# Will this change to a Trainium2 kernel pass its check?

The kernel runs 3 model parts in a row (tinyllama, hgrn, minicpm2) on the 8 cores of one Trainium2 chip. It is written with Tile and Bass and kept as a source tree under src/, which a build step joins into one file. The check builds it, runs it in the instruction-level simulator with the race detector on, and compares the outputs with a reference. The source before the change passes.

## The change

~~~diff
--- a/src/common/stream.py
+++ b/src/common/stream.py
@@ -1,6 +1,6 @@
 from concourse import mybir
 from src.common.ctx import BF16
-RING = 3
+RING = 6
 class Load:
     def __init__(self, name, first, last, pieces, aside=False):
         self.name, self.first, self.last, self.pieces, self.aside = name, first, last, pieces, aside
--- a/src/hgrn/plan.py
+++ b/src/hgrn/plan.py
@@ -29,7 +29,7 @@
     Load("wg2", "proj", "gatesB", by_ktiles(KT, 640, 2, lambda ins: [(0, ins["hgrn_w_f"]), (256, ins["hgrn_w_u"]), (448, ins["hgrn_w_y"])])),
     Load("wp2", "proj", "mix", rows_192("hgrn_w_o_own")),
     Load("wgu2", "downB", "proj3", _gate_up),
-    Load("wd2", "gatesB", "up3", by_ktiles(4, 1536, 1, lambda ins: [(0, ins["hgrn_w_mdown"])])),
+    Load("wd2", "downB", "up3", by_ktiles(4, 1536, 1, lambda ins: [(0, ins["hgrn_w_mdown"])])),
 ]
 def join_ends(cx):
     for t in cx.stream.arrived["wg2"]:
--- a/src/minicpm2/plan.py
+++ b/src/minicpm2/plan.py
@@ -27,7 +27,7 @@
     return [(t[:], ins["minicpm2_w_down"].rearrange("(k p) n -> p k n", p=120))]
 LOADS = [
     Load("k_past", "downB", "proj2", _past("minicpm2_k_past")),
-    Load("wq3", "gatesB", "qkv3", by_ktiles(KT, 320, 4, lambda ins: [(at, ins["minicpm2_w_" + x]) for at, x in ((0, "q"), (192, "k"), (256, "v"))])),
+    Load("wq3", "tail", "qkv3", by_ktiles(KT, 320, 4, lambda ins: [(at, ins["minicpm2_w_" + x]) for at, x in ((0, "q"), (192, "k"), (256, "v"))])),
     Load("v_past", "tail", "mix", _past("minicpm2_v_past")),
     Load("wp3", "tail", "proj3", rows_192("minicpm2_w_o_own")),
     Load("wgu3", "qkv3", "up3", by_ktiles(KT, 960, 1, lambda ins: [(0, ins["minicpm2_w_gate"]), (480, ins["minicpm2_w_up"])])),
--- a/src/schedule.py
+++ b/src/schedule.py
@@ -14,10 +14,10 @@
 GROUPS = (
     ("mixA", "mixB", "xg1A", "xg1 sums A", "mixC", "xg1B", "xg1 sums B", "xg1C", "xg1 sums C"),
     (
-        "part1A", "y0gA", "y0g sums A", "part1B", "part1C", "y0gB", "y0g sums B", "zA", "y0gC", "y0g sums C", "zB", "zT",
-        "xg2A", "xg2 sums A", "xg2T", "xg2 sums T", "xg2B", "xg2 sums B", "zD", "part2T", "part2A", "x3",
+        "part1A", "y0gA", "y0g sums A", "part1B", "part1C", "y0gB", "y0g sums B", "zA", "y0gC", "y0g sums C", "xg2A",
+        "xg2 sums A", "zB", "zT", "xg2T", "xg2 sums T", "xg2B", "xg2 sums B", "zD", "part2T", "part2A", "x3",
     ),
-    ("y0", "xg2D", "xg2 sums D", "m", "part2B", "x4", "part2D", "y1AB", "y2", "y1C"),
+    ("xg2D", "xg2 sums D", "m", "y0", "x4", "part2B", "part2D", "y2", "y1AB", "y1C"),
 )
 UP, DOWN = (6, 0, 1, 2), (3, 4, 5)
 ORDERED = {getattr(mybir.EngineType, e) for e in ("PE", "Activation", "DVE", "Pool", "SP")}
@@ -35,15 +35,17 @@
         with tc.manual_schedule(engines=ORDERED):
             start(cx)
             tinyllama(cx)
-            minicpm2(cx, *hgrn(cx))
+            minicpm2(cx, hgrn(cx))
             cx.exchange.finish()
 def start(cx):
     consts.warm(cx)
     consts.identity(cx, "ident", BF16)
     consts.identity(cx, "ident32", F32)
     inputs.load(cx)
-    cx.stream.feed("vec_rows", "wo1", "x_own", "own_rows", "bias_o")
-    cx.stream.feed("wgu1", count=5)
+    cx.stream.feed("vec_rows", "wo1")
+    cx.stream.feed("wgu1", count=4)
+    cx.stream.feed("x_own", "own_rows", "bias_o")
+    cx.stream.feed("wgu1", count=3)
     cx.exchange = Exchange(cx, [[(name, EXCHANGES[name]) for name in group] for group in GROUPS])
 def tinyllama(cx):
     consts.build(cx)
@@ -55,7 +57,7 @@
     gates.prepare(cx)
     a, b, c = (project1.run(cx, chunk, n) for n, chunk in enumerate(ALL))
     cx.stream.hold(some(a, 1))
-    cx.stream.feed("wgu1", count=3)
+    cx.stream.feed("wgu1", count=2)
     go(a, woven)
     some(b, 3)
     up, scale = mlp1.up_by_rows(cx, A, (3, 4, 5)), mlp1.row(cx, A)
@@ -64,26 +66,26 @@
     go(b)
     some(up, 6)
     some(scale, 1)
-    some(c, 3)
+    some(up, 3)
     go(scale)
+    scale = mlp1.row(cx, B)
     some(up, 2)
-    go(c)
-    scale = mlp1.row(cx, B)
-    some(up, 3)
     some(scale, 1)
     some(up, 2)
     go(scale, up)
     up, scale = mlp1.up(cx, B, UP), mlp1.row(cx, C)
     some(up, 1)
+    some(c, 3)
+    some(up, 1)
+    go(c, up)
     some(scale, 1)
-    some(up, 1)
-    go(scale, up, mlp1.down(cx, A, DOWN))
+    go(mlp1.down(cx, A, DOWN), scale)
     up, summed = mlp1.up(cx, C, UP), finish1.reduce(cx, A, 3)
     some(up, 2)
     cx.stream.hold(some(up, 1))
     go(summed)
 def hgrn(cx):
-    cx.stream.feed("k_past", "wgu2")
+    cx.stream.feed("k_past", "wgu2", "wd2")
     p2.join_ends(cx)
     go(mlp1.down(cx, B, DOWN), mlp1.down(cx, C, DOWN))
     gated, summed, turning = gates.run(cx, A, (6, 0, 1, 2, 4)), finish1.reduce(cx, B, 5), cache.turn(cx, (3, 5))
@@ -92,56 +94,46 @@
     go(gated, summed)
     some(turning, 2)
     go(scan.run(cx, A, [A]), finish1.reduce(cx, C, 3))
-    some(turning, 8)
-    gated = gates.run(cx, B, (6, 0, 1, 2, 4))
-    cx.stream.hold(some(gated, 1))
-    cx.stream.feed("wd2", "wq3")
-    go(gated)
-    a, b = project2.run(cx, A, A, 3), project2.run(cx, B, B, 4)
-    gated = gates.run(cx, C, (5, 6, 0, 1, 2))
-    some(a, 1)
-    some(gated, 1)
-    go(scan.run(cx, B, [B]), gated)
-    sent = scan.run(cx, C, [TAIL, BODY])
+    some(turning, 5)
+    a = project2.run(cx, A, A, 3)
+    some(a, 2)
+    go(gates.run(cx, B, (6, 0, 1, 2, 4)), a, scan.run(cx, B, [B]), gates.run(cx, C, (5, 6, 0, 1, 2)))
+    up, sent = mlp2.up(cx, A, (3, 4), early=1), scan.run(cx, C, [TAIL, BODY])
+    some(up, 1)
     some(sent, 1)
-    go(a)
+    scale = mlp2.row(cx, A)
+    some(scale, 1)
     qkv3.prepare(cx)
-    go(turning)
-    some(b, 1)
-    go(project2.run(cx, TAIL, C, 6), b, sent)
-    scale, up = mlp2.row(cx, A), mlp2.up(cx, A, (0, 1), early=1)
+    go(turning, scale, project2.run(cx, TAIL, C, 6), project2.run(cx, B, B, 5), up, sent)
+    few, down, scale = mlp2.few(cx, TAIL, (0, 1)), mlp2.down(cx, A, (2, 3, 4)), mlp2.row(cx, B)
+    cx.stream.hold(some(few, 1))
+    cx.stream.feed("wq3", "v_past", "wp3")
+    go(few, down)
     some(scale, 1)
+    go(finish2.reduce(cx, TAIL, TAIL, 5), scale)
+    up = mlp2.up(cx, B, (0, 1))
     some(up, 1)
-    go(scale, up)
-    few, down = mlp2.few(cx, TAIL, (2, 3)), mlp2.down(cx, A, (4, 5, 6))
-    cx.stream.hold(some(few, 1))
-    cx.stream.feed("v_past", "wp3")
-    go(few, down, finish2.reduce(cx, TAIL, TAIL, 2))
-    scale, up, stored = mlp2.row(cx, B, False), mlp2.up(cx, B, (0, 1)), finish1.store(cx, 5)
-    go(scale)
-    some(up, 1)
-    some(stored, 1)
-    return up, stored
-def minicpm2(cx, b, stored):
+    return up
+def minicpm2(cx, b):
     asking, scored, mixed = qkv3.run(cx), scores.run(cx), mix.run(cx)
     cx.stream.hold(some(asking, 1))
     cx.stream.feed("wgu3")
     go(project2.run(cx, BODY, C, 6), asking)
     some(scored, 1)
     cx.stream.feed("wd3")
-    go(b, scored, mixed, stored)
-    scale, d = mlp2.row(cx, BODY, False), mlp2.up(cx, BODY, (4, 5))
-    go(mlp2.down(cx, B, (4, 5, 6)), finish2.reduce(cx, A, A, 1), scale)
-    some(d, 1)
-    go(project3.run(cx), d, mlp2.down(cx, BODY, (4, 5, 6)), finish2.reduce(cx, B, B, 2))
-    raised, stored = mlp3.up(cx), finish2.store(cx, (A, B), 3)
+    go(b, scored, mixed)
+    scale, d, stored = mlp2.row(cx, BODY), mlp2.up(cx, BODY, (4, 5)), finish1.store(cx, 3)
+    go(scale, d)
+    some(stored, 1)
+    go(project3.run(cx), mlp2.down(cx, B, (4, 5, 6)), mlp2.down(cx, BODY, (4, 5, 6)), stored)
+    raised = mlp3.up(cx)
     some(raised, 12)
-    some(stored, 1)
-    go(raised, mlp3.down(cx))
+    go(finish2.reduce(cx, A, A, 1), raised, finish2.reduce(cx, B, B, 2), mlp3.down(cx))
     last = finish3.run(cx)
     some(last, 1)
-    go(finish2.reduce(cx, BODY, BODY, 3), stored)
-    stored = finish2.store(cx, (C,), 2)
-    some(stored, 1)
-    go(last, stored)
+    ab, d = finish2.store(cx, (A, B), 3), finish2.store(cx, (C,), 4)
+    some(ab, 1)
+    go(finish2.reduce(cx, BODY, BODY, 2))
+    some(d, 1)
+    go(last, ab, d)
 
~~~

## Review

The diff raises RING in src/common/stream.py from 3 to 6 and moves the first names of two Load entries. The question for this file: what does RING bound, how do the first and last names place a load's memory, and what do feed and hold make a transfer wait for?

~~~text
$ cat -n src/common/stream.py | sed -n '1,80p'
1	from concourse import mybir
2	from src.common.ctx import BF16
3	RING = 3
4	class Load:
5	    def __init__(self, name, first, last, pieces, aside=False):
6	        self.name, self.first, self.last, self.pieces, self.aside = name, first, last, pieces, aside
7	    def buffers(self):
8	        out = []
9	        for i, (shape, *_) in enumerate(self.pieces):
10	            size = 2
11	            for n in shape[1:]:
12	                size *= n
13	            out.append((f"{self.name}.{i}", size, self.first, self.last))
14	        return out
15	class Stream:
16	    def __init__(self, cx, loads):
17	        self.cx, self.turn, self.gate = cx, 0, None
18	        self.loads = {load.name: load for load in loads}
19	        self.arrived = {load.name: [] for load in loads}
20	        self.ring = [cx.tc.alloc_semaphore(f"weights{i}") for i in range(RING)]
21	    def feed(self, *names, count=None):
22	        for name in names:
23	            todo = self.loads[name].pieces[len(self.arrived[name]) :]
24	            for shape, fill, *prepare in todo[:count]:
25	                self._start(name, shape, fill, *prepare)
26	    def hold(self, instruction):
27	        self.gate = instruction
28	    def _start(self, name, shape, fill, prepare=None):
29	        cx, aside = self.cx, self.loads[name].aside
30	        if aside:
31	            semaphore, queue = cx.tc.alloc_semaphore(f"aside {name}{len(self.arrived[name])}"), cx.nc.scalar
32	        else:
33	            semaphore, queue = self.ring[self.turn % RING], cx.nc.sync
34	            self.turn += 1
35	        tile = cx.tile(f"{name}.{len(self.arrived[name])}", shape, BF16)
36	        parts = fill(cx.ins, tile)
37	        if prepare is not None:
38	            prepare(cx.nc, tile)
39	        with cx.tc.tile_critical(name="load", done={(semaphore, 16 * len(parts)): [tile]}):
40	            section = cx.tc.active_crit_inst
41	            for dst, src in parts:
42	                queue.dma_start(out=dst, in_=src).then_inc(semaphore, 16)
43	        if self.gate is not None and not aside:
44	            how = mybir.DependencyInfo(mybir.DependencyClass.Sync, mybir.DependencyReason.DATA)
45	            cx.tc.add_manual_dep(section, self.gate.ins.name, how, reason="weights held for an exchange")
46	            self.gate = None
47	        self.arrived[name].append(tile)
48	    def ktile(self, name, k, *more):
49	        for tile in [tile for load in (name, *more) for tile in self.arrived[load]]:
50	            if k < tile.shape[1]:
51	                return tile[:, k, :]
52	            k -= tile.shape[1]
53	        raise IndexError((name, k))
54	def by_ktiles(count, columns, chunk, parts):
55	    def piece(k, n):
56	        def fill(ins, t):
57	            out = []
58	            for at, src in parts(ins):
59	                src = src.rearrange("(kt p) n -> p kt n", p=128)[:, k : k + n]
60	                out.append((t[:, :, at : at + src.shape[2]], src))
61	            return out
62	        return [128, n, columns], fill
63	    return [piece(k, min(chunk, count - k)) for k in range(0, count, chunk)]
~~~

For a load not marked aside, Stream takes ring semaphore turn modulo RING and hangs the hold gate on the next such section only; each piece is placed by its load's first and last names. The question for src/schedule.py, from the diff's hunks: in which order do the stages run, and what do the unchanged lines around feed, hold and go do?

~~~text
$ cat -n src/schedule.py | sed -n '1,80p'
1	from concourse import bass, mybir
2	from src.common import arena, consts, matmul, vectors
3	from src.common.chunks import A, ALL, B, BODY, C, TAIL
4	from src.common.ctx import BF16, F32, Ctx
5	from src.common.exchange import Exchange
6	from src.common.stream import Stream
7	from src.common.weave import run as go, some
8	from src.tinyllama import plan as p1, inputs, qkv as qkv1, attention, project as project1, mlp as mlp1, finish as finish1
9	from src.hgrn import plan as p2, gates, scan, project as project2, mlp as mlp2, finish as finish2
10	from src.minicpm2 import plan as p3, cache, qkv as qkv3, scores, mix, project as project3, mlp as mlp3, finish as finish3
11	LOADS = vectors.LOADS + p1.LOADS + p2.LOADS + p3.LOADS
12	BUFFERS = consts.BUFFERS + p1.BUFFERS + p2.BUFFERS + p3.BUFFERS + [b for load in LOADS for b in load.buffers()]
13	EXCHANGES = p1.EXCHANGES | p2.EXCHANGES | p3.EXCHANGES
14	GROUPS = (
15	    ("mixA", "mixB", "xg1A", "xg1 sums A", "mixC", "xg1B", "xg1 sums B", "xg1C", "xg1 sums C"),
16	    (
17	        "part1A", "y0gA", "y0g sums A", "part1B", "part1C", "y0gB", "y0g sums B", "zA", "y0gC", "y0g sums C", "zB", "zT",
18	        "xg2A", "xg2 sums A", "xg2T", "xg2 sums T", "xg2B", "xg2 sums B", "zD", "part2T", "part2A", "x3",
19	    ),
20	    ("y0", "xg2D", "xg2 sums D", "m", "part2B", "x4", "part2D", "y1AB", "y2", "y1C"),
21	)
22	UP, DOWN = (6, 0, 1, 2), (3, 4, 5)
23	ORDERED = {getattr(mybir.EngineType, e) for e in ("PE", "Activation", "DVE", "Pool", "SP")}
24	def run(tc, ins, outs):
25	    places = arena.solve(BUFFERS)
26	    with tc.tile_pool(name="arena", bufs=1) as sbuf, tc.psum_pool(name="banks", bufs=1) as psum:
27	        cx = Ctx(tc, dict(ins), outs, sbuf, psum, places)
28	        owned = bass.ds((cx.pid % 6) * 256, 256)
29	        for name in ("hgrn_w_o", "minicpm2_w_o"):
30	            cx.ins[name + "_own"] = cx.ins[name][:, owned]
31	        for name in vectors.OWNED:
32	            cx.ins[name + "_own"] = cx.ins[name][owned]
33	        cx.ins["tinyllama_x_own"] = cx.ins["tinyllama_x"][:, bass.ds(cx.pid * 256, 256)]
34	        cx.stream = Stream(cx, LOADS)
35	        with tc.manual_schedule(engines=ORDERED):
36	            start(cx)
37	            tinyllama(cx)
38	            minicpm2(cx, *hgrn(cx))
39	            cx.exchange.finish()
40	def start(cx):
41	    consts.warm(cx)
42	    consts.identity(cx, "ident", BF16)
43	    consts.identity(cx, "ident32", F32)
44	    inputs.load(cx)
45	    cx.stream.feed("vec_rows", "wo1", "x_own", "own_rows", "bias_o")
46	    cx.stream.feed("wgu1", count=5)
47	    cx.exchange = Exchange(cx, [[(name, EXCHANGES[name]) for name in group] for group in GROUPS])
48	def tinyllama(cx):
49	    consts.build(cx)
50	    qkv1.prepare(cx)
51	    matmul.keep_warm(cx, 7168, 4)
52	    woven = attention.run(cx)
53	    some(woven, 1)
54	    vectors.turn(cx)
55	    gates.prepare(cx)
56	    a, b, c = (project1.run(cx, chunk, n) for n, chunk in enumerate(ALL))
57	    cx.stream.hold(some(a, 1))
58	    cx.stream.feed("wgu1", count=3)
59	    go(a, woven)
60	    some(b, 3)
61	    up, scale = mlp1.up_by_rows(cx, A, (3, 4, 5)), mlp1.row(cx, A)
62	    cx.stream.hold(some(up, 1))
63	    cx.stream.feed("wgu1", "wd1", "wg2", "wp2")
64	    go(b)
65	    some(up, 6)
66	    some(scale, 1)
67	    some(c, 3)
68	    go(scale)
69	    some(up, 2)
70	    go(c)
71	    scale = mlp1.row(cx, B)
72	    some(up, 3)
73	    some(scale, 1)
74	    some(up, 2)
75	    go(scale, up)
76	    up, scale = mlp1.up(cx, B, UP), mlp1.row(cx, C)
77	    some(up, 1)
78	    some(scale, 1)
79	    some(up, 1)
80	    go(scale, up, mlp1.down(cx, A, DOWN))
~~~

Alongside the schedule, the diff moves wd2 in src/hgrn/plan.py from first name gatesB to downB. The question for this file: which tiles does it declare with which first and last names, where do wgu2 and wd2 lie in that list, and which pieces does each have?

~~~text
$ cat -n src/hgrn/plan.py | sed -n '1,60p'
1	from src.common.chunks import A, B, BODY, TAIL
2	from src.common.ctx import BF16, F32
3	from src.common.stream import Load, by_ktiles
4	from src.hgrn.config import KT
5	BUFFERS = [
6	    ("half_bias", 8, "in", "gatesB"), ("ones_row", 256, "in", "mix"),
7	    ("row3", 512, "gatesA", "gatesB", 2), ("gate_pre", 512, "gatesA", "gatesB", 2), ("gate_tanh", 512, "gatesA", "gatesB", 2),
8	    ("keep", 512, "gatesA", "proj2", 4), ("leave", 512, "gatesA", "gatesB", 2), ("feed", 512, "gatesA", "proj2", 4),
9	    ("lift2", 512, "gatesA", "gatesB", 2), ("side2", 256, "gatesA", "proj2", 4), ("trail", 512, "gatesA", "proj2", 4),
10	    ("z", 256, "gatesA", "mix", 6), ("z_fullA", 2048, "upA", "proj2"), ("z_halfA", 2304, "upA", "proj2"),
11	    ("z_fullB", 2048, "upA", "proj2"), ("z_halfB", 2304, "upA", "proj2"), ("z_fullT", 384, "upA", "tail"), ("z_halfT", 448, "upA", "tail"),
12	    ("z_fullD", 1664, "upA", "mix"), ("z_halfD", 1888, "upA", "mix"),
13	    ("xn2", 1024, "proj2", "up3", 4), ("xg2", 512, "proj2", "mix", 4), ("xg2_allA", 4096, "upA", "tail"), ("xg2_allB", 4096, "upA", "scores"),
14	    ("xg2_allT", 768, "upA", "tail"), ("xg2_allD", 3328, "qkv3", "proj3"),
15	    ("row4", 512, "proj2", "proj3", 4), ("hid2", 1024, "proj2", "up3", 4),
16	    ("part2", 4096, "tail", "up3", 3), ("part2T", 768, "tail", "up3"),
17	    ("recv2A", 4096, "upA", "up3"), ("recv2T", 768, "upA", "qkv3"), ("recv2B", 4096, "qkv3", "up3"), ("recv2D", 3328, "qkv3", "up3"),
18	    ("y1", 1536, "proj2", "fin3"), ("landing", 4096, "qkv3", "fin3"), ("x3", 100, "proj2", "up3"), ("x3_all", 832, "upA", "qkv3"),
19	]
20	def rows_192(name):
21	    def fill(ins, t):
22	        src = ins[name]
23	        whole = src.rearrange("(c r) n -> r c n", r=192)
24	        pairs = src.rearrange("(j h r) n -> h r j n", h=2, r=192)
25	        return [(t[:, 0:8], whole[0:128]), (t[0:64, 8:12], pairs[0, 128:192]), (t[64:128, 8:12], pairs[1, 128:192])]
26	    return [([128, KT, 256], fill)]
27	_gate_up = by_ktiles(KT, 1024, 1, lambda ins: [(0, ins["hgrn_w_mgate"]), (512, ins["hgrn_w_mup"])])
28	LOADS = [
29	    Load("wg2", "proj", "gatesB", by_ktiles(KT, 640, 2, lambda ins: [(0, ins["hgrn_w_f"]), (256, ins["hgrn_w_u"]), (448, ins["hgrn_w_y"])])),
30	    Load("wp2", "proj", "mix", rows_192("hgrn_w_o_own")),
31	    Load("wgu2", "downB", "proj3", _gate_up),
32	    Load("wd2", "gatesB", "up3", by_ktiles(4, 1536, 1, lambda ins: [(0, ins["hgrn_w_mdown"])])),
33	]
34	def join_ends(cx):
35	    for t in cx.stream.arrived["wg2"]:
36	        cx.nc.scalar.copy(t[:, :, 192:256], t[:, :, 384:448])
37	def _part(c):
38	    return {
39	        "z": [("z_full", c.name, [128, 8, c.n], BF16), ("z_half", c.name, [128, 9, c.n], BF16)],
40	        "xg2": [("xg2_all", c.name, [128, 8, 2 * c.n], BF16)],
41	        "xg2 sums ": [("sums_all", "xg2" + c.name, [8, c.n], F32)],
42	        "part2": [("recv2", c.name, [128, 8, 2 * c.n], BF16)],
43	    }
44	EXCHANGES = {name + c.name: tiles for c in (A, B, TAIL, BODY) for name, tiles in _part(c).items()}
45	EXCHANGES["y1AB"] = [("dram", "y1AB", [8, 128, 512], BF16)]
46	EXCHANGES["y1C"] = [("landing", "y1C", [128, 8, 256], BF16)]
47	EXCHANGES["x3"] = [("x3_all", "", [128, 8, 50], BF16)]
~~~

src/hgrn/plan.py gives each tile a first and last name, wd2 after wgu2; src/schedule.py lines 25-27 solve those places once. The question, from arena.solve on line 25: which bytes may two tiles share, and what keeps a tile from one that overlaps it?

~~~text
$ cat -n src/common/arena.py | sed -n '1,70p'
1	import random
2	from src.common.timeline import STAGE
3	LIMIT = 207 * 1024
4	ALIGN = 32
5	TRIES = 4000
6	def solve(buffers):
7	    rows = []
8	    for name, size, first, last, *slots in buffers:
9	        step, slots = -(-size // ALIGN) * ALIGN, slots[0] if slots else 1
10	        rows.append((step * slots, name, STAGE[first], STAGE[last], step, slots))
11	    assert len({r[1] for r in rows}) == len(rows), "two buffers share a name"
12	    tops = []
13	    for seed in range(TRIES):
14	        shuffle = random.Random(seed)
15	        weight = {r[1]: r[0] * (r[3] - r[2] + 2) * shuffle.uniform(0.4, 1.0) for r in rows}
16	        places, top = _place(sorted(rows, key=lambda r: (-weight[r[1]], r[1])))
17	        if top <= LIMIT:
18	            return places
19	        tops.append(top)
20	    raise AssertionError(f"no room: {min(tops)}; needed by stage {_needed(rows)}")
21	def _place(rows):
22	    placed, places = [], {}
23	    for total, name, first, last, step, slots in rows:
24	        at = 0
25	        for low, high in sorted((o, o + t) for o, t, f, l in placed if f <= last and first <= l):
26	            if at + total <= low:
27	                break
28	            at = max(at, high)
29	        placed.append((at, total, first, last))
30	        places[name] = (at, step, slots)
31	    return places, max(o + t for o, t, _, _ in placed)
32	def _needed(rows):
33	    return {stage: sum(r[0] for r in rows if r[2] <= n <= r[3]) for stage, n in STAGE.items()}
~~~

The Ctx built on line 27 of src/schedule.py hands out tiles, and arena.solve fixes their places. The question for src/common/ctx.py: how does cx.tile turn a place into a tile, and which PSUM banks does it give out?

~~~text
$ cat -n src/common/ctx.py | sed -n '1,70p'
1	from concourse import mybir
2	BF16, F32, I32 = mybir.dt.bfloat16, mybir.dt.float32, mybir.dt.int32
3	ALU, ACT = mybir.AluOpType, mybir.ActivationFunctionType
4	BANK = 2048
5	class Ctx:
6	    def __init__(self, tc, ins, outs, sbuf, psum, places):
7	        self.tc, self.nc, self.ins, self.outs = tc, tc.nc, ins, outs
8	        self.sbuf, self.psum, self.places = sbuf, psum, places
9	        self.live, self.turns = {}, {}
10	        self.pid = self.nc.sync.partition_id()
11	    def tile(self, name, shape, dtype, chunk=""):
12	        place = name + chunk if name + chunk in self.places else name
13	        offset, step, slots = self.places[place]
14	        turn = self.turns.get(place, 0)
15	        self.turns[place] = turn + 1
16	        size = 2 if dtype == BF16 else 4
17	        for n in shape[1:]:
18	            size *= n
19	        assert size <= step, f"{name}: {size} bytes in a buffer of {step}"
20	        t = self.sbuf.tile(list(shape), dtype, offset=offset + (turn % slots) * step, name=f"{name}{turn}")
21	        self.live[name + chunk] = t
22	        return t
23	    def __getitem__(self, name):
24	        return self.live[name]
25	    def bank(self, shape, dtype, ring):
26	        turn = self.turns.get(ring, 0)
27	        self.turns[ring] = turn + 1
28	        return self.psum.tile(list(shape), dtype, offset=ring[turn % len(ring)] * BANK, name=f"bank{ring[turn % len(ring)]}")
~~~

The diff reorders the names inside GROUPS in src/schedule.py, which line 47 passes to Exchange. The question for src/common/exchange.py: what does the order in a group decide, which semaphores count each exchange, and who waits for which count?

~~~text
$ cat -n src/common/exchange.py | sed -n '1,80p'
1	from concourse import mybir
2	from concourse.replica_groups import get_cc_xor_peer_info
3	from src.common.ctx import F32
4	GROUPS = [list(range(8))]
5	ARMS = 256
6	FROM_ALL = "recv3"
7	DRAM = "dram"
8	SLOTS = 64
9	LOOSE = 6
10	ROWS = "R p f -> S p R f"
11	class Exchange:
12	    def __init__(self, cx, groups):
13	        self.cx, self.groups, self.at, self.todo, self.unread = cx, groups, -1, [], {}
14	        self._open_next()
15	    def _open_next(self):
16	        self.at += 1
17	        if self.at == len(self.groups):
18	            return
19	        cx, group = self.cx, self.groups[self.at]
20	        self.todo = [name for name, _ in group]
21	        self._settle()
22	        landing = [self._landing(*tile) for _, tiles in group for tile in tiles]
23	        slots = SLOTS if self.at == 0 else 2 * len(group)
24	        self.opening = cx.tc.collective(replica_groups=GROUPS, shared_outs=landing, sems=slots, stream=f"group{self.at % 2}")
25	        self.cc = self.opening.__enter__()
26	        self.free = list(self.cc.sems)
27	    def _landing(self, buffer, chunk, shape, dtype):
28	        cx = self.cx
29	        if buffer != DRAM:
30	            tile = cx.tile(buffer, shape, dtype, chunk)
31	            if buffer == FROM_ALL:
32	                cx.nc.gpsimd.memset(tile[:], 0.0)
33	            return tile[:]
34	        cx.live[DRAM + chunk] = cx.nc.dram_tensor(f"landing_{chunk}", list(shape), dtype)
35	        return cx[DRAM + chunk][:, :, :]
36	    def _sent(self, name):
37	        assert self.todo.pop(0) == name, name
38	        if not self.todo:
39	            self.opening.__exit__(None, None, None)
40	            self._open_next()
41	    def _settle(self, loose=LOOSE):
42	        for key in list(self.unread)[: max(len(self.unread) - loose, 0)]:
43	            cc, slot, count, sources = self.unread.pop(key)
44	            cc.wait_inc(slot, count, acquire_for_writing=sources, block_collective=True)
45	    def finish(self):
46	        self._settle(0)
47	    def hold(self, instruction):
48	        cx = self.cx
49	        gate = cx.nc.gpsimd.memset(cx.tile("tiny", [1, 1], F32)[:], 0.0)
50	        how = mybir.DependencyInfo(mybir.DependencyClass.Sync, mybir.DependencyReason.DATA)
51	        cx.tc.add_manual_dep(gate.ins, instruction.ins.name, how, reason="one exchange after the other")
52	    def send(self, name, parts, form="repeat"):
53	        assert self.todo[0] == name, (self.todo, name)
54	        self._settle()
55	        cc, arrived, read = self.cc, self.free.pop(), self.free.pop()
56	        total = 0
57	        for dst, src, pattern in parts:
58	            total += cc.remote_dma_broadcast_einops(dst, src, remote_sem=arrived, local_sem=read, **{form: pattern})
59	        cc.wait_inc(arrived, total, acquire=[dst for dst, _, _ in parts])
60	        count = len(parts) * self.cx.nc.gpsimd.remote_dma_broadcast_local_sem_inc
61	        self.unread[name] = (cc, read, count, [src for _, src, _ in parts])
62	        self._sent(name)
63	    def send_192(self, name, full, half, sent_full, sent_half):
64	        self.send(name, [(full, sent_full, ROWS), (half[0:64, 1:9], sent_half, ROWS), (half[64:128, 0:8], sent_half, ROWS)])
65	    def send_words(self, name, dst, src):
66	        self.send(name, [(dst[:].bitcast(F32), src[:].bitcast(F32), ROWS)])
67	    def send_to_rank0(self, name, dst, slot, src):
68	        assert self.todo[0] == name, (self.todo, name)
69	        cx, cc, arrived = self.cx, self.cc, self.free.pop()
70	        for arm in cx.tc.SwitchCoreId([mybir.EngineType.Pool], n=ARMS):
71	            rank = arm.logical % 8
72	            peer = _route(arm, rank, 0)
73	            for to, what in zip(slot(rank), src):
74	                cc.remote_dma(to, what, remote_sem=arrived, pid=peer.peer_pid, routing_id=peer.peer_routing_id, dma_engine_mask=peer.peer_dma_mask)
75	            if rank == 0:
76	                engines = len(src) * sum(bin(_route(arm, r, 0).peer_dma_mask).count("1") for r in range(8))
77	                cc.wait_inc(arrived, engines, acquire=[dst])
78	        self._sent(name)
79	def _route(arm, sender, receiver):
80	    return get_cc_xor_peer_info(arm.logical - arm.logical % 8 + sender, sender ^ receiver, node_id_4=arm.node_id_4)
~~~

Overlapping places come from the arena stages, cx.bank hands out one PSUM offset per ring turn, and Exchange.send asserts the order of names. The diff now lists gates B, project2 A, scan B and gates C in one go call. The question for src/hgrn/gates.py: which tiles and banks does each step allocate, and where are the yields?

~~~text
$ cat -n src/hgrn/gates.py | sed -n '1,75p'
1	from src.common import glu, matmul, norm, vectors
2	from src.common.ctx import ACT, ALU, BF16, F32
3	from src.hgrn.config import D, KT, OWNERS
4	COLUMNS = {"f0": 0, "u0": 256, "f1u1": 128, "y0": 448, "y1": 512}
5	def prepare(cx):
6	    half = cx.tile("half_bias", [128, 2], F32)
7	    cx.nc.vector.tensor_scalar(out=half[:], in0=vectors.columns(cx, "hgrn_b_f", 2), scalar1=1.5, scalar2=0.5, op0=ALU.add, op1=ALU.mult)
8	def run(cx, chunk, banks):
9	    x, n = cx["y0g_all" + chunk.name], chunk.n
10	    ktiles = [(k, x[:, k // 2, (k % 2) * n : (k % 2) * n + n]) for k in range(KT)]
11	    ps, keeps = {}, []
12	    scale = norm.gathered_row(cx, cx["sums_ally0g" + chunk.name][:OWNERS], D, "row3", (7,), chunk.name, on_pool=False)
13	    for (name, at), bank in zip(COLUMNS.items(), banks):
14	        ps[name] = cx.bank([128, n], F32, (bank,))
15	        last = matmul.accumulate(cx, [(ps[name][:], lambda k: cx.stream.ktile("wg2", k)[:, at : at + 128])], ktiles)
16	        if name == "f0":
17	            next(scale)
18	        if name == "f1u1":
19	            next(scale)
20	            row = cx["row3" + chunk.name]
21	            keeps.append(_keep_and_feed(cx, 0, ps["f0"][:], ps["u0"][:], row))
22	            keeps.append(_keep_and_feed(cx, 1, ps[name][0:64], ps[name][64:128], row))
23	        yield last
24	    sides = [cx.tile("side2", [rows, n], BF16) for rows in (128, 64)]
25	    glu.silu_scaled(cx, ps["y0"][:], row[:], sides[0][:])
26	    glu.silu_scaled(cx, ps["y1"][64:128], row[64:128], sides[1][:])
27	    cx.live["channels" + chunk.name] = [(*keep, side) for keep, side in zip(keeps, sides)]
28	def _keep_and_feed(cx, n, f, u, row):
29	    nc, (rows, tokens) = cx.nc, f.shape
30	    shape = [rows, tokens]
31	    pre, tanh = cx.tile("gate_pre", shape, F32), cx.tile("gate_tanh", shape, F32)
32	    nc.vector.tensor_tensor(out=pre[:], in0=f, in1=row[:rows], op=ALU.mult)
33	    nc.scalar.activation(out=tanh[:], in_=pre[:], func=ACT.Tanh, scale=0.5, bias=cx["half_bias"][:rows, n : n + 1])
34	    lift, feed = cx.tile("lift2", shape, F32), cx.tile("feed", shape, F32)
35	    at = u.start_partition()
36	    nc.vector.tensor_tensor(out=lift[:], in0=u, in1=row[at : at + rows], op=ALU.mult)
37	    keep, leave = cx.tile("keep", shape, F32), cx.tile("leave", shape, F32)
38	    nc.vector.tensor_scalar(out=leave[:], in0=tanh[:], scalar1=-0.5, scalar2=0.5, op0=ALU.mult, op1=ALU.add)
39	    nc.vector.tensor_scalar(out=keep[:], in0=tanh[:], scalar1=0.5, scalar2=0.5, op0=ALU.mult, op1=ALU.add)
40	    nc.vector.scalar_tensor_tensor(out=feed[:], in0=lift[:], scalar=vectors.column(cx, "hgrn_b_u", n)[:rows], in1=leave[:], op0=ALU.add, op1=ALU.mult)
41	    return keep, feed
~~~

gates.run yields once for each of its five column groups, and publishes the channels entry for its chunk on line 27 after the last yield. The question for src/common/weave.py, named by the go and some of src/schedule.py line 7: does go alternate the generators step by step, or run each to its end in turn?

~~~text
$ cat -n src/common/weave.py | sed -n '1,40p'
1	def run(*stages):
2	    for stage in stages:
3	        for _ in stage:
4	            pass
5	def some(stage, units):
6	    out = None
7	    for _ in range(units):
8	        out = next(stage, None)
9	    return out
~~~

go runs each generator to its end before the next, so only generators advanced by some stay open. In the diff mlp2.up(cx, A, (3, 4), early=1) is advanced once before go(turning, scale, ...). The question for src/hgrn/mlp.py: does that first step leave a bank unread, and what do row and few allocate?

~~~text
$ cat -n src/hgrn/mlp.py | sed -n '1,70p'
1	from src.common import glu, matmul, norm, pipeline
2	from src.common.ctx import ACT, ALU, BF16, F32
3	from src.hgrn.config import D, KT, OWNERS
4	def row(cx, whole, on_pool=True):
5	    return norm.gathered_row(cx, cx["sums_allxg2" + whole.name][:OWNERS], D, "row4", (7,), whole.name, on_pool)
6	def up(cx, part, ring, early=0):
7	    x, n = cx["xg2_all" + part.name], part.n
8	    hid = cx.tile("hid2", [128, 4, n], BF16, part.name)
9	    ktiles = [(k, x[:, k // 2, (k % 2) * n : (k % 2) * n + n]) for k in range(KT)]
10	    waiting = []
11	    for i in (0, 2):
12	        ps = cx.bank([128, 2, 2, n], F32, ring)
13	        for j in range(2):
14	            for side in range(2):
15	                at = side * 512 + (i + j) * 128
16	                last = matmul.accumulate(cx, [(ps[:, j, side], lambda k, at=at: cx.stream.ktile("wgu2", k)[:, at : at + 128])], ktiles)
17	        waiting.append((i, ps))
18	        if i >= 2 * early:
19	            for j, ps in waiting:
20	                glu.gated(cx, ps[:], cx["row4" + part.name][:], hid[:, j : j + 2, :])
21	            waiting = []
22	        yield last
23	def down(cx, part, ring):
24	    hid, n = cx["hid2" + part.name], part.n
25	    out = cx.tile("part2", [128, 8, 2, n], BF16, part.name)
26	    cx.nc.gpsimd.memset(out[:, OWNERS:], 0.0)
27	    def weights(s, m, k):
28	        at = s * 256 + m * 128
29	        return cx.stream.ktile("wd2", k)[:, at : at + 128]
30	    used = [hid, *cx.stream.arrived["wd2"]]
31	    pipeline.sums(cx, "down2", [128, 2, n], ring, OWNERS, [(k, hid[:, k, :]) for k in range(4)], weights, used, (out, lambda s: out[:, s]))
32	    yield
33	    _send(cx, part, out)
34	    yield
35	def _send(cx, part, out):
36	    recv = cx["recv2" + part.name]
37	    cx.exchange.send("part2" + part.name, [(recv[:], out[:].rearrange("p s m t -> p s (m t)"), "R p S f -> S p R f")], form="rearrange")
38	def few(cx, part, banks):
39	    nc, x, n, scale = cx.nc, cx["xg2_all" + part.name], part.n, row(cx, part)
40	    hid = cx.tile("hid2", [128, 4, n], BF16, part.name)
41	    ktiles = [(k, x[:, k // 2, (k % 2) * n : (k % 2) * n + n]) for k in range(KT)]
42	    ps = cx.bank([128, 2, 4, n], F32, (banks[0],))
43	    for tile in range(8):
44	        side, i = tile // 4, tile % 4
45	        if tile in (1, 7):
46	            next(scale)
47	        at = side * 512 + i * 128
48	        last = matmul.accumulate(cx, [(ps[:, side, i], lambda k: cx.stream.ktile("wgu2", k)[:, at : at + 128])], ktiles)
49	    by = cx["row4" + part.name][:].unsqueeze(1).to_broadcast([128, 8, n])
50	    pre, side = cx.tile("pre", [128, 2, 4, n], F32), cx.tile("side", [128, 4, n], BF16)
51	    nc.vector.tensor_tensor(out=pre[:].rearrange("p s i t -> p (s i) t"), in0=ps[:].rearrange("p s i t -> p (s i) t"), in1=by, op=ALU.mult)
52	    nc.scalar.activation(out=side[:], in_=pre[:, 0], func=ACT.Silu)
53	    nc.vector.tensor_tensor(out=hid[:], in0=side[:], in1=pre[:, 1], op=ALU.mult)
54	    yield last
55	    out = cx.tile("part2", [128, 8, 2, n], BF16, part.name)
56	    nc.gpsimd.memset(out[:, OWNERS:], 0.0)
57	    ps = cx.bank([128, OWNERS, 2, n], F32, (banks[1],))
58	    for s in range(OWNERS):
59	        for m in range(2):
60	            at = s * 256 + m * 128
61	            matmul.accumulate(cx, [(ps[:, s, m], lambda k: cx.stream.ktile("wd2", k)[:, at : at + 128])], [(k, hid[:, k, :]) for k in range(4)])
62	    nc.vector.tensor_copy(out[:, :OWNERS], ps[:])
63	    _send(cx, part, out)
64	    yield
~~~

With early=1 the first step of mlp2.up leaves its bank unread until the second step, line 18, and the first bank of ring (3, 4) is 3; row uses bank 7. cache.turn gets banks (3, 5) in src/schedule.py. The question for src/minicpm2/cache.py: how many steps does turn have, and does each take a bank from that ring?

~~~text
$ grep -rnE '.*' src/minicpm2/cache.py
1:from src.common import transpose
2:from src.common.ctx import BF16
3:from src.minicpm2.config import BLOCKS, PAIRS
4:from src.minicpm2.plan import past
5:def turn(cx, ring):
6:    nc = cx.nc
7:    kT = cx.tile("kT3", [128, PAIRS, 642], BF16)
8:    for j in range(PAIRS):
9:        ps = cx.bank([128, BLOCKS * 128], BF16, ring)
10:        for two in range(2):
11:            blocks = [(k * 128, past(cx, "k_past", 2 * j + two, k)) for k in range(BLOCKS)]
12:            transpose.to_bank(cx, ps, blocks, at=two * 64)
13:        (nc.scalar.copy if j % 2 else nc.vector.tensor_copy)(kT[:, j, 0:640], ps[:])
14:        yield
~~~

Lines 8-14 show that turn takes one bank per pair from ring (3, 5) and yields PAIRS times, so steps left after the partial advances decide whether bank 3 is taken again. The question: what is PAIRS, on which lines of src/schedule.py is turning advanced, and where do gatesB and downB stand in STAGE?

~~~text
$ grep -rnE 'PAIRS|turning|STAGE|"gatesB"|"downB"|"proj2",' src
src/minicpm2/config.py:4:KT, OWNERS, PAIRS, BLOCKS = 12, 6, 12, 5
src/minicpm2/plan.py:4:from src.minicpm2.config import BLOCKS, KT, PAIRS, SEQS
src/minicpm2/plan.py:6:    ("kT3", PAIRS * 642 * 2, "gatesA", "scores"),
src/minicpm2/plan.py:7:    ("h3", KT * 24 * 2, "qkv3", "qkv3"), ("flat3", 1280, "qkv3", "qkv3"), ("angles3", 128, "proj2", "qkv3"),
src/minicpm2/plan.py:8:    ("rot3", 1024, "qkv3", "qkv3", 3), ("turned3", 512, "qkv3", "qkv3"), ("new_v", 128, "proj2", "mix"),
src/minicpm2/plan.py:9:    ("qz", 1880, "proj2", "scores"), ("own3", 48, "proj2", "mix"), ("spread3", 48, "mix", "mix"),
src/minicpm2/plan.py:10:    ("p3", 1284, "scores", "mix"), ("pT3", 720, "mix", "mix"), ("p_new", 144, "proj2", "mix"),
src/minicpm2/plan.py:13:    ("xn3", 192, "proj3", "proj3"), ("sq3", 96, "proj3", "proj3"), ("x4", 100, "proj2", "fin3"), ("x4_all", 832, "qkv3", "fin3"),
src/minicpm2/plan.py:29:    Load("k_past", "downB", "proj2", _past("minicpm2_k_past")),
src/minicpm2/plan.py:30:    Load("wq3", "gatesB", "qkv3", by_ktiles(KT, 320, 4, lambda ins: [(at, ins["minicpm2_w_" + x]) for at, x in ((0, "q"), (192, "k"), (256, "v"))])),
src/minicpm2/cache.py:3:from src.minicpm2.config import BLOCKS, PAIRS
src/minicpm2/cache.py:7:    kT = cx.tile("kT3", [128, PAIRS, 642], BF16)
src/minicpm2/cache.py:8:    for j in range(PAIRS):
src/minicpm2/scores.py:3:from src.minicpm2.config import PAIRS, ROWS
src/minicpm2/scores.py:8:        for j in range(PAIRS):
src/minicpm2/scores.py:9:            nc.tensor.matmul(ps[:, lo:hi], lhsT=qz[:, 72 * j : 72 * j + 72], rhs=kT[:, j, lo:hi], start=j == 0, stop=j == PAIRS - 1)
src/schedule.py:89:    gated, summed, turning = gates.run(cx, A, (6, 0, 1, 2, 4)), finish1.reduce(cx, B, 5), cache.turn(cx, (3, 5))
src/schedule.py:93:    some(turning, 2)
src/schedule.py:95:    some(turning, 8)
src/schedule.py:109:    go(turning)
src/common/arena.py:2:from src.common.timeline import STAGE
src/common/arena.py:10:        rows.append((step * slots, name, STAGE[first], STAGE[last], step, slots))
src/common/arena.py:33:    return {stage: sum(r[0] for r in rows if r[2] <= n <= r[3]) for stage, n in STAGE.items()}
src/common/consts.py:22:    ("y_own", 1536, "proj2", LAST, 2),
src/common/timeline.py:5:    "downB",
src/common/timeline.py:7:    "gatesB",
src/common/timeline.py:8:    "proj2",
src/common/timeline.py:13:STAGE = {name: n for n, name in enumerate(NAMES)}
src/tinyllama/inputs.py:30:    cx.live["turning"] = []
src/tinyllama/inputs.py:35:        cx["turning"].append(ps)
src/tinyllama/inputs.py:42:    for g, ps in zip(range(0, KT, 4), cx["turning"]):
src/tinyllama/plan.py:13:    ("row2", 512, "upA", "upC", 3), ("hid1A", 1536, "upA", "downA"), ("hid1B", 1536, "upB", "downB"), ("hid1C", 1536, "upC", "downB"),
src/tinyllama/plan.py:14:    ("part1", 4096, "downA", "gatesB", 3), ("recv1A", 4096, "upA", "upC"), ("recv1B", 4096, "upA", "gatesA"), ("recv1C", 4096, "upA", "gatesA"),
src/tinyllama/plan.py:16:    ("y0g_allA", 4096, "upA", "gatesA"), ("y0g_allB", 4096, "upA", "gatesB"), ("y0g_allC", 4096, "upA", "gatesB"),
src/tinyllama/plan.py:50:    Load("wd1", "proj", "downB", _down + [([128, 1, 2048], _down_last, _pad)]),
src/tinyllama/attention.py:7:PAIRS = HEADS // 2
src/tinyllama/attention.py:88:        self.banks = [cx.bank([128, 2, 512], F32, (2 * pair,)) for pair in range(PAIRS)]
src/tinyllama/attention.py:113:        self.mixed = self.mixed or cx.bank([128, PAIRS, 128], F32, (MIXED[t],))
src/tinyllama/attention.py:120:        mixT = cx.tile("mixT", [128, PAIRS, 128], BF16)
src/hgrn/plan.py:6:    ("half_bias", 8, "in", "gatesB"), ("ones_row", 256, "in", "mix"),
(49 lines in all)
~~~

PAIRS is 12, turning is advanced on lines 93, 95 and 109 of the old schedule, and gatesB and downB stand on lines 7 and 5 of timeline.py. Under the diff 2 + 5 = 7 steps precede go(turning). The question: do other users of ring (3, 4) shift its first bank off 3, and who else calls cx.bank?

~~~text
$ grep -rnE '\.bank\(|\(3, 4\)' src
src/minicpm2/mix.py:7:    ps = cx.bank([128, BLOCKS, ROWS], BF16, (0,))
src/minicpm2/mix.py:12:    new = cx.bank([SEQS, ROWS], BF16, (1,))
src/minicpm2/mix.py:18:    out = cx.bank([128, 6, 64], F32, (6,))
src/minicpm2/mix.py:32:    ps = cx.bank([64, 6, 128], BF16, (0,))
src/minicpm2/mlp.py:8:    gate, lift = (cx.bank([SEQS, HIDDEN], F32, (n,)) for n in (4, 5))
src/minicpm2/mlp.py:16:    ps = cx.bank([120, 4, SEQS], BF16, (6,))
src/minicpm2/mlp.py:23:    ps = cx.bank([128, 384], F32, (0,))
src/minicpm2/project.py:8:    banks = [cx.bank([128, SEQS], F32, (1 + m,)) for m in range(2)]
src/minicpm2/finish.py:9:    ps = cx.bank([128, 384], F32, (1,))
src/minicpm2/cache.py:9:        ps = cx.bank([128, BLOCKS * 128], BF16, ring)
src/minicpm2/scores.py:6:    ps = cx.bank([ROWS, 1024], F32, (2,))
src/minicpm2/qkv.py:27:    ps = cx.bank([SEQS, 320], F32, (0,))
src/minicpm2/qkv.py:49:    ps = cx.bank([64, 4, SEQS], BF16, (1,))
src/common/norm.py:30:    ps = cx.bank([128, n], F32, ring)
src/common/norm.py:37:    ps = cx.bank([tokens, 1], F32, ring)
src/common/norm.py:51:    ps = cx.bank([tokens, 1], F32, ring)
src/common/vectors.py:28:    nc, ps = cx.nc, cx.bank([128, COUNT], BF16, (7,))
src/common/matmul.py:10:    ps = cx.bank([128, 512], F32, (bank,))
src/common/pipeline.py:4:    banks = [cx.bank(shape, F32, (b,)) for b in ring[: min(len(ring), units)]]
src/common/residual.py:7:    ps = cx.bank([128, n], F32, ring)
src/common/residual.py:22:    ps = cx.bank([1, n], F32, (7,))
src/common/residual.py:32:        ps = cx.bank([128, 256], BF16, ring)
src/tinyllama/inputs.py:10:    nc, ps = cx.nc, cx.bank([128, 2 * TT, 128], BF16, (5,))
src/tinyllama/inputs.py:32:        ps = cx.bank([128, 4, 128], BF16, (0, 1, 2, 3))
src/tinyllama/mlp.py:23:    banks = [cx.bank([128, 2, 2, n], F32, (bank,)) for bank in ring]
src/tinyllama/mlp.py:40:        ps = cx.bank([128, 2, 2, n], F32, ring)
src/tinyllama/project.py:6:    ps = cx.bank([128, 2, n], F32, (bank,))
src/tinyllama/attention.py:88:        self.banks = [cx.bank([128, 2, 512], F32, (2 * pair,)) for pair in range(PAIRS)]
src/tinyllama/attention.py:105:        ps = cx.bank([128, 2, t + 1, 128], BF16, (4 + pair,))
src/tinyllama/attention.py:113:        self.mixed = self.mixed or cx.bank([128, PAIRS, 128], F32, (MIXED[t],))
src/tinyllama/qkv.py:11:    ps = cx.live[f"qkv{t}"] = cx.bank([128, 3, 128], F32, (4 + t,))
src/tinyllama/qkv.py:25:    ps = cx.live["rotated"] = cx.bank([128, 448], F32, (SWAPPED,))
src/hgrn/gates.py:14:        ps[name] = cx.bank([128, n], F32, (bank,))
src/hgrn/mlp.py:12:        ps = cx.bank([128, 2, 2, n], F32, ring)
src/hgrn/mlp.py:42:    ps = cx.bank([128, 2, 4, n], F32, (banks[0],))
src/hgrn/mlp.py:57:    ps = cx.bank([128, OWNERS, 2, n], F32, (banks[1],))
src/hgrn/project.py:8:    ps = cx.bank([128, 2, n], F32, (bank,))
~~~

No line of src/ writes the literal ring (3, 4), so its turn starts at 0 and mlp2.up A likely takes bank 3 first; the listed lines are the callers of cx.bank. The five turn steps left take banks 3 and 5 in alternation while up's tile is unread. Open hazards are the arena places, semaphores and the scheduler's handling of overlaps. How does the check end?

## Verdict

1. The change advances mlp2.up(cx, A, (3, 4), early=1) by one step, then runs go(turning, scale, ..., up, sent). Before, go(turning) ended first, and up used ring (0, 1).
2. src/common/weave.py lines 1-4: go finishes each generator before the next, so up's second step follows the rest of turning.
3. src/hgrn/mlp.py lines 11-22: with early=1 the first step fills a bank, leaves it in waiting and yields. glu.gated reads it in the second step. Ring (3, 4) appears nowhere else as a literal, so src/common/ctx.py lines 26-28 start it at bank 3.
4. src/minicpm2/cache.py lines 8-14: 12 steps, one bank of (3, 5) each. 2 + 5 = 7 are done, so 12 - 7 = 5 remain, and alternation takes bank 3 at least twice. Line 13 copies each out.
5. The new bank 3 tile must wait for glu.gated, which is issued after turning's transposes, copies and up's second matmuls. With engine order fixed (src/schedule.py line 35), this is likely a cycle. The scheduler's overlap rule was not read.
6. Closed: gates B and scan B run in sequence, and the bank that project1 C takes in src/tinyllama/project.py line 6 is bank 2 by its index.
7. Open: arena places, as gates C follows project2 A while gate_pre ends at gatesB and xg2 starts at proj2; RING's semaphores; exchange order; arena size with wd2 from downB. Step 5 weighs most.

Forecast: deadlock.

## The check

~~~text
tile_stack_tinyllama_hgrn_minicpm2.py: 42 modules, 1564 lines
E   concourse.bass_interp.DeadlockException: Deadlock detected!
E   Tile gate_tanh2_2694 (needed by I-2696, InstActivation from src/hgrn/gates.py:33) is waiting for a slot of tag 'offset=86080 bytes=512 bufs=1 align_bytes=32' of pool 'arena' (bufs=1); live tiles on the bytes of that tag's free slots: xn20_2624.
E   Tile bank7_2785 (needed by I-2786, InstMatmult from src/common/norm.py:38) is waiting for a slot of tag 'offset=14336 bytes=2048 bufs=1 align_bytes=32' of pool 'banks' (bufs=1); all of that tag's slots are held by bank7_2751.
E   If the tiles on a line above must be live at the same time, raise bufs= for their tag or give some of them another tag.
E   If tiles on the same bytes must be live at the same time, give one of them other bytes, for example with offset= or a larger ring window.
Core 0 deadlocked waiting for tile slot gate_tanh2_2694 (space=SB, bytes=65536, tag=Some("offset=86080 bytes=512 bufs=1 align_bytes=32_arena_95")) in I-2696
Core 0 deadlocked waiting for tile slot bank7_2785 (space=PSUM, bytes=262144, tag=Some("offset=14336 bytes=2048 bufs=1 align_bytes=32_banks_98")) in I-2786
(cores stuck: [0]; every core's waits and its program are in check.log)
1 failed
~~~

## Finding the cause

The build stops at gate_tanh2, whose bytes at offset 86080 are held by xn20; the second line names bank 7 from src/common/norm.py. In the listing of src/hgrn/plan.py gate_tanh ends at gatesB and xn2 starts at proj2. The question for src/hgrn/project.py: in which step of project2.run is xn2 allocated, and with which neighbours?

~~~text
$ cat -n src/hgrn/project.py | sed -n '1,50p'
1	from src.common import matmul, residual
2	from src.common.chunks import within
3	from src.common.ctx import F32
4	from src.tinyllama.project import kept
5	def run(cx, chunk, whole, bank):
6	    nc, n = cx.nc, chunk.n
7	    y = cx["y0" + whole.name][:, :, within(chunk, whole)]
8	    ps = cx.bank([128, 2, n], F32, (bank,))
9	    nc.tensor.matmul(ps[:], lhsT=cx["ident"][:], rhs=y, start=True, stop=False)
10	    for m in range(2):
11	        nc.tensor.matmul(ps[:, m], lhsT=cx.stream.arrived["bias_o"][0][:, m * 128 : m * 128 + 128], rhs=cx["ones_row"][:, :n], start=False, stop=False)
12	    targets = [(ps[:, m], lambda k, m=m: cx.stream.ktile("wp2", k)[:, m * 128 : m * 128 + 128]) for m in range(2)]
13	    last = matmul.accumulate(cx, targets, ktiles(cx["z_full" + chunk.name], cx["z_half" + chunk.name]), first=False)
14	    yield last
15	    residual.gather(cx, chunk, kept(cx, chunk, ps, "hgrn_g_m", "xg2", "xn2"), "xg2")
16	    yield
17	    residual.send_sums(cx, chunk, "xg2")
18	    yield
19	def ktiles(full, half):
20	    return [(k, full[:, k, :]) for k in range(8)] + [(8 + j, half[:, 2 * j + 1, :]) for j in range(4)]
~~~

xn2 and xg2 are allocated in the second step of project2.run, line 15, through kept; the diff runs two steps of project2 A before gates B. The question for src/tinyllama/project.py, where kept is imported from: which tiles does kept allocate?

~~~text
$ cat -n src/tinyllama/project.py | sed -n '1,40p'
1	from src.common import matmul, residual
2	from src.common.ctx import ACT, BF16, F32
3	from src.tinyllama.config import KT
4	def run(cx, chunk, bank):
5	    nc, mix, own, n = cx.nc, cx["mix_all" + chunk.name], cx.stream.arrived["x_own"][0], chunk.n
6	    ps = cx.bank([128, 2, n], F32, (bank,))
7	    for m in range(2):
8	        nc.tensor.matmul(ps[:, m], lhsT=own[:, chunk.lo // 128, m * 128 : m * 128 + 128], rhs=cx["ident"][:], start=m == 0, stop=False)
9	    targets = [(ps[:, m], lambda k, m=m: cx.stream.ktile("wo1", k)[:, m * 128 : m * 128 + 128]) for m in range(2)]
10	    ktiles = [(k, mix[:, k // 2, (k % 2) * n : (k % 2) * n + n]) for k in range(KT)]
11	    yield matmul.accumulate(cx, targets, ktiles[:1], first=False, last=False)
12	    last = matmul.accumulate(cx, targets, ktiles[1:], first=False)
13	    sent = kept(cx, chunk, ps, "tinyllama_g_m", "xg1", "xn1")
14	    yield last
15	    residual.gather(cx, chunk, sent, "xg1")
16	    yield
17	    residual.send_sums(cx, chunk, "xg1")
18	    yield
19	def kept(cx, chunk, ps, gain, name, to):
20	    nc, n = cx.nc, chunk.n
21	    sent = residual.with_gain(cx, chunk, ps[:], gain, name)
22	    sq, xn = cx.tile("sq", [128, 2, n], BF16, name + chunk.name), cx.tile(to, [128, 2, n], F32, chunk.name)
23	    nc.scalar.activation(out=sq[:], in_=ps[:], func=ACT.Square)
24	    nc.scalar.copy(xn[:], ps[:])
25	    return sent
~~~

The listing of src/hgrn/project.py, lines 15-17, hands the result of kept to residual.gather and then calls residual.send_sums. The question for src/common/residual.py: which tiles do gather and send_sums allocate for project2 A while gates C is still to come, and which banks do they take?

~~~text
$ cat -n src/common/residual.py | sed -n '1,50p'
1	from concourse import mybir
2	from src.common import vectors
3	from src.common.ctx import ACT, ALU, BF16, F32
4	from src.common.exchange import DRAM, ROWS
5	def reduce_received(cx, received, residual, out, ring):
6	    nc, n = cx.nc, received.shape[2]
7	    ps = cx.bank([128, n], F32, ring)
8	    for r in range(8):
9	        nc.tensor.matmul(ps[:], lhsT=cx["ident"][:], rhs=received[:, r, :], start=r == 0, stop=r == 7)
10	    nc.vector.tensor_tensor(out=out, in0=ps[:].rearrange("p (m t) -> p m t", m=2), in1=residual, op=ALU.add)
11	def with_gain(cx, chunk, x, gain, name):
12	    n = chunk.n
13	    sent = cx.tile(name, [128, 2, n], BF16)
14	    g = vectors.columns(cx, gain, 2).unsqueeze(2).to_broadcast([128, 2, n])
15	    cx.nc.vector.tensor_tensor(out=sent[:], in0=x, in1=g, op=ALU.mult)
16	    return sent
17	def gather(cx, chunk, sent, name):
18	    every = cx[name + "_all" + chunk.name]
19	    cx.exchange.send(name + chunk.name, [(every[:], sent[:].rearrange("p m t -> p (m t)"), ROWS)])
20	def send_sums(cx, chunk, name):
21	    nc, n, sq = cx.nc, chunk.n, cx["sq" + name + chunk.name]
22	    ps = cx.bank([1, n], F32, (7,))
23	    for m in range(2):
24	        nc.tensor.matmul(ps[:], lhsT=cx["ones"][:], rhs=sq[:, m, :], start=m == 0, stop=m == 1)
25	    sums = cx.tile("sums", [1, n], F32)
26	    nc.vector.tensor_copy(sums[:], ps[:])
27	    cx.exchange.send(f"{name} sums {chunk.name}", [(cx["sums_all" + name + chunk.name][:], sums[:], "R p f -> S (R p) f")])
28	def store(cx, name, cols, out, owners, ring):
29	    nc, groups = cx.nc, len(cols)
30	    own = cx.tile("y_own", [128, groups, 256], BF16)
31	    for g, part in enumerate(cols):
32	        ps = cx.bank([128, 256], BF16, ring)
33	        for m in range(2):
34	            nc.tensor.transpose(ps[:, m * 128 : m * 128 + 128], part[:, m], cx["ident"][:])
35	        nc.scalar.copy(own[:, g, :], ps[:])
36	    sent = own[:].rearrange("p g c -> p (g c)")
37	    if DRAM + name in cx.live:
38	        every = cx[DRAM + name]
39	        cx.exchange.send_to_rank0(name, every[:, :, :], lambda r: [every[r]], [sent])
40	        out = out.rearrange("(g p) (r c) -> g r p c", p=128, r=owners)
41	        src = [every[:owners, :, g * 256 : g * 256 + 256] for g in range(groups)]
42	    else:
43	        every = cx["landing" + name]
44	        cx.exchange.send_to_rank0(name, every[:], lambda r: [every[:, r]], [sent])
45	        out = out.rearrange("(g p) (r c) -> g p r c", p=128, r=owners)
46	        src = [every[:, :owners, g * 256 : g * 256 + 256] for g in range(groups)]
47	    yield
48	    for arm in cx.tc.SwitchCoreId([mybir.EngineType.SP], n=128):
49	        if arm.logical % 8 == 0:
50	            for g in range(groups):
~~~

arena.solve compares the stage numbers that src/common/timeline.py gives to the names, and gatesB stands on line 7 there, proj2 on line 8. The question: what is the complete order of the stages, so that first and last names can be set against the order of src/schedule.py?

~~~text
$ cat -n src/common/timeline.py | sed -n '1,20p'
1	NAMES = (
2	    "in", "attn",
3	    "proj",
4	    "upA", "upB", "downA", "upC",
5	    "downB",
6	    "gatesA",
7	    "gatesB",
8	    "proj2",
9	    "tail",
10	    "qkv3", "scores", "mix", "proj3",
11	    "up3", "fin3",
12	)
13	STAGE = {name: n for n, name in enumerate(NAMES)}
14	FIRST, LAST = NAMES[0], NAMES[-1]
~~~

kept, with_gain and send_sums allocate sq, xn2, xg2 and sums; stages run downB, gatesA, gatesB, proj2, tail. The question: where do the buffers sq and sums begin and end, so that xn2 and xg2 are the names that may still fall on gate bytes, and which buffers end at gatesA?

~~~text
$ grep -rnE '\("sq|\("sums|"gatesA"\)|"xg1"|"tiny"|\("pre"|"gatesA", [0-9]' src
src/minicpm2/project.py:14:    sq = cx.tile("sq3", [128, 2, SEQS], BF16)
src/minicpm2/plan.py:13:    ("xn3", 192, "proj3", "proj3"), ("sq3", 96, "proj3", "proj3"), ("x4", 100, "proj2", "fin3"), ("x4_all", 832, "qkv3", "fin3"),
src/common/norm.py:6:    mean = cx.tile("tiny", shape, F32)
src/common/norm.py:11:    lifted, out = cx.tile("tiny", [rows, n], F32), cx.tile("tiny", [rows, n], F32)
src/common/norm.py:17:    guess, y0 = cx.tile("tiny", shape, I32), cx.tile("tiny", shape, I32)
src/common/norm.py:22:        square, rest, better = (cx.tile("tiny", shape, F32) for _ in range(3))
src/common/norm.py:40:        scale, by = cx.tile("tiny", [tokens, 1], F32), dim**0.5
src/common/norm.py:41:        lifted = cx.tile("tiny", [tokens, 1], F32)
src/common/norm.py:56:    out = cx.tile("tiny", [parts.shape[0], parts.shape[2]], F32)
src/common/consts.py:15:    ("tiny", 32, FIRST, LAST, 40),
src/common/consts.py:16:    ("sums", 512, "proj", "proj3", 4),
src/common/consts.py:17:    ("sums_all", 512, FIRST, "proj3", 10),
src/common/consts.py:18:    ("pre", 2048, "upA", "proj3", 2),
src/common/consts.py:21:    ("sq", 512, "proj", "qkv3", 3),
src/common/exchange.py:49:        gate = cx.nc.gpsimd.memset(cx.tile("tiny", [1, 1], F32)[:], 0.0)
src/common/glu.py:4:    pre = cx.tile("pre", [128, n], F32)
src/common/glu.py:9:    pre, side = cx.tile("pre", [128, m, 2, n], F32), cx.tile("side", [128, m, n], BF16)
src/common/glu.py:16:    pre, lift, side = cx.tile("pre", [64, n], F32), cx.tile("lift", [64, n], BF16), cx.tile("side", [64, n], BF16)
src/common/softmax.py:7:    low = cx.tile("tiny", list(scores.shape[:2]), F32)
src/common/softmax.py:12:    total = cx.tile("tiny", list(low.shape), F32)
src/common/softmax.py:18:    inverse = cx.tile("tiny", list(total.shape), F32)
src/common/residual.py:25:    sums = cx.tile("sums", [1, n], F32)
src/tinyllama/inputs.py:22:    sums, junk = cx.tile("tiny", [128, 1], F32), cx.tile("junk", [128, 2048], BF16)
src/tinyllama/project.py:13:    sent = kept(cx, chunk, ps, "tinyllama_g_m", "xg1", "xn1")
src/tinyllama/project.py:15:    residual.gather(cx, chunk, sent, "xg1")
src/tinyllama/project.py:17:    residual.send_sums(cx, chunk, "xg1")
src/tinyllama/project.py:22:    sq, xn = cx.tile("sq", [128, 2, n], BF16, name + chunk.name), cx.tile(to, [128, 2, n], F32, chunk.name)
src/tinyllama/plan.py:11:    ("xn1", 1024, "proj", "gatesA", 3), ("xg1", 512, "proj", "gatesA", 3),
src/tinyllama/plan.py:14:    ("part1", 4096, "downA", "gatesB", 3), ("recv1A", 4096, "upA", "upC"), ("recv1B", 4096, "upA", "gatesA"), ("recv1C", 4096, "upA", "gatesA"),
src/tinyllama/plan.py:16:    ("y0g_allA", 4096, "upA", "gatesA"), ("y0g_allB", 4096, "upA", "gatesB"), ("y0g_allC", 4096, "upA", "gatesB"),
src/tinyllama/plan.py:59:        "xg1": [("xg1_all", c.name, every, BF16)],
src/tinyllama/plan.py:60:        "xg1 sums ": [("sums_all", "xg1" + c.name, [8, c.n], F32)],
src/tinyllama/plan.py:63:        "y0g sums ": [("sums_all", "y0g" + c.name, [8, c.n], F32)],
src/tinyllama/finish.py:9:    sq = cx.tile("sq", [128, 2, n], BF16, "y0g" + chunk.name)
src/hgrn/mlp.py:50:    pre, side = cx.tile("pre", [128, 2, 4, n], F32), cx.tile("side", [128, 4, n], BF16)
src/hgrn/plan.py:41:        "xg2 sums ": [("sums_all", "xg2" + c.name, [8, c.n], F32)],
src/hgrn/finish.py:14:    x3, sq = cx["x3"], cx.tile("sq", [128, 2, 24], BF16)
~~~

The reading of src/hgrn/mlp.py left bank 3 unread over the rest of turning, and the build stopped earlier. The question for the changed src/schedule.py: what do the lines from hgrn on hold now, which banks are taken while up A's first step stays unread, and which stages come after gates C?

~~~text
$ cat -n src/schedule.py | sed -n '86,140p'
86	    go(summed)
87	def hgrn(cx):
88	    cx.stream.feed("k_past", "wgu2", "wd2")
89	    p2.join_ends(cx)
90	    go(mlp1.down(cx, B, DOWN), mlp1.down(cx, C, DOWN))
91	    gated, summed, turning = gates.run(cx, A, (6, 0, 1, 2, 4)), finish1.reduce(cx, B, 5), cache.turn(cx, (3, 5))
92	    some(gated, 2)
93	    some(summed, 1)
94	    go(gated, summed)
95	    some(turning, 2)
96	    go(scan.run(cx, A, [A]), finish1.reduce(cx, C, 3))
97	    some(turning, 5)
98	    a = project2.run(cx, A, A, 3)
99	    some(a, 2)
100	    go(gates.run(cx, B, (6, 0, 1, 2, 4)), a, scan.run(cx, B, [B]), gates.run(cx, C, (5, 6, 0, 1, 2)))
101	    up, sent = mlp2.up(cx, A, (3, 4), early=1), scan.run(cx, C, [TAIL, BODY])
102	    some(up, 1)
103	    some(sent, 1)
104	    scale = mlp2.row(cx, A)
105	    some(scale, 1)
106	    qkv3.prepare(cx)
107	    go(turning, scale, project2.run(cx, TAIL, C, 6), project2.run(cx, B, B, 5), up, sent)
108	    few, down, scale = mlp2.few(cx, TAIL, (0, 1)), mlp2.down(cx, A, (2, 3, 4)), mlp2.row(cx, B)
109	    cx.stream.hold(some(few, 1))
110	    cx.stream.feed("wq3", "v_past", "wp3")
111	    go(few, down)
112	    some(scale, 1)
113	    go(finish2.reduce(cx, TAIL, TAIL, 5), scale)
114	    up = mlp2.up(cx, B, (0, 1))
115	    some(up, 1)
116	    return up
117	def minicpm2(cx, b):
118	    asking, scored, mixed = qkv3.run(cx), scores.run(cx), mix.run(cx)
119	    cx.stream.hold(some(asking, 1))
120	    cx.stream.feed("wgu3")
121	    go(project2.run(cx, BODY, C, 6), asking)
122	    some(scored, 1)
123	    cx.stream.feed("wd3")
124	    go(b, scored, mixed)
125	    scale, d, stored = mlp2.row(cx, BODY), mlp2.up(cx, BODY, (4, 5)), finish1.store(cx, 3)
126	    go(scale, d)
127	    some(stored, 1)
128	    go(project3.run(cx), mlp2.down(cx, B, (4, 5, 6)), mlp2.down(cx, BODY, (4, 5, 6)), stored)
129	    raised = mlp3.up(cx)
130	    some(raised, 12)
131	    go(finish2.reduce(cx, A, A, 1), raised, finish2.reduce(cx, B, B, 2), mlp3.down(cx))
132	    last = finish3.run(cx)
133	    some(last, 1)
134	    ab, d = finish2.store(cx, (A, B), 3), finish2.store(cx, (C,), 4)
135	    some(ab, 1)
136	    go(finish2.reduce(cx, BODY, BODY, 2))
137	    some(d, 1)
138	    go(last, ab, d)
~~~

The error line for bank 7 names norm.py line 38. The question for src/common/norm.py: where does gathered_row take its bank?

~~~text
$ grep -rnE '.*' src/common/norm.py
1:from concourse import mybir
2:from src.common.ctx import ALU, F32, I32
3:EPS = 1e-6
4:def scale_columns(cx, sums, dim):
5:    nc, shape = cx.nc, list(sums.shape)
6:    mean = cx.tile("tiny", shape, F32)
7:    nc.vector.tensor_scalar(out=mean[:], in0=sums, scalar1=1.0 / dim, scalar2=EPS, op0=ALU.mult, op1=ALU.add)
8:    return rsqrt(cx, mean)
9:def inverse_root(cx, sums, dim):
10:    nc, (rows, n) = cx.nc, sums.shape
11:    lifted, out = cx.tile("tiny", [rows, n], F32), cx.tile("tiny", [rows, n], F32)
12:    nc.gpsimd.tensor_scalar(out=lifted[:], in0=sums, scalar1=dim * EPS, scalar2=None, op0=ALU.add)
13:    nc.gpsimd.tensor_tensor(out=out[:], in0=lifted[:], in1=cx["power"][:rows].to_broadcast([rows, n]), op=ALU.pow)
14:    return out
15:def rsqrt(cx, x):
16:    nc, shape = cx.nc, list(x.shape)
17:    guess, y0 = cx.tile("tiny", shape, I32), cx.tile("tiny", shape, I32)
18:    nc.vector.tensor_scalar(out=guess[:], in0=x[:].bitcast(I32), scalar1=1, scalar2=None, op0=ALU.logical_shift_right)
19:    nc.vector.tensor_scalar(out=y0[:], in0=guess[:], scalar1=-1.0, scalar2=float(0x5F1FFFF9), op0=ALU.mult, op1=ALU.add)
20:    y = y0[:].bitcast(F32)
21:    for slope, top in ((0.703952253, 0.703952253 * 2.38924456), (0.5, 1.5)):
22:        square, rest, better = (cx.tile("tiny", shape, F32) for _ in range(3))
23:        nc.vector.tensor_tensor(out=square[:], in0=y, in1=y, op=ALU.mult)
24:        nc.vector.scalar_tensor_tensor(out=rest[:], in0=square[:], scalar=-slope, in1=x[:], op0=ALU.mult, op1=ALU.mult)
25:        nc.vector.scalar_tensor_tensor(out=better[:], in0=rest[:], scalar=top, in1=y, op0=ALU.add, op1=ALU.mult)
26:        y = better[:]
27:    return better
28:def row_broadcast(cx, scale, name, ring, chunk="", by=1.0):
29:    nc, n = cx.nc, scale.shape[0]
30:    ps = cx.bank([128, n], F32, ring)
31:    nc.tensor.matmul(ps[:], lhsT=scale[:].to_broadcast([n, 128]), rhs=cx["ident32"][:n, :n], start=True, stop=True)
32:    out = cx.tile(name, [128, n], F32, chunk)
33:    nc.scalar.mul(out[:], ps[:], by)
34:    return out
35:def gathered_row(cx, sums, dim, name, ring, chunk, on_pool=True):
36:    nc, (senders, tokens) = cx.nc, sums.shape
37:    ps = cx.bank([tokens, 1], F32, ring)
38:    nc.tensor.matmul(ps[:], lhsT=sums, rhs=cx["ones32"][:senders, 0:1], start=True, stop=True)
39:    if on_pool:
40:        scale, by = cx.tile("tiny", [tokens, 1], F32), dim**0.5
(58 lines in all)
~~~

gathered_row takes bank 7 on line 37 and starts it with the matmul on line 38; the shown lines do not show where it yields. sq and sums live past gatesB, so xn2 and xg2 are the tiles of that step still placed from proj2; xn1 and xg1 are among those ending at gatesA. Does starting xn2 and xg2 at gatesB, with bank 4 first for up A, let the kernel pass?

The message names gate_tanh2 waiting for bytes held by xn20. New line 99 of src/schedule.py, some(a, 2), runs project2 A's second step before gates B and C; that step allocates xg2 and xn2 (src/tinyllama/project.py lines 21-22). src/hgrn/plan.py line 13 starts both at proj2, while gate_tanh ends at gatesB, so the arena was free to let gate_tanh share bytes with either; the message shows it for xn20. xn2 is likely still needed by finish2, issued later, so the slot cannot come free. Bank 7 likely waits behind the stuck gates. A second cycle stands behind it: line 101 gives up A ring (3, 4), its first bank 3 is unread until its second step, and line 107 runs turning on (3, 5) before that. Bank 4 first avoids it.

~~~diff
--- a/src/hgrn/plan.py
+++ b/src/hgrn/plan.py
@@ -10,7 +10,7 @@
     ("z", 256, "gatesA", "mix", 6), ("z_fullA", 2048, "upA", "proj2"), ("z_halfA", 2304, "upA", "proj2"),
     ("z_fullB", 2048, "upA", "proj2"), ("z_halfB", 2304, "upA", "proj2"), ("z_fullT", 384, "upA", "tail"), ("z_halfT", 448, "upA", "tail"),
     ("z_fullD", 1664, "upA", "mix"), ("z_halfD", 1888, "upA", "mix"),
-    ("xn2", 1024, "proj2", "up3", 4), ("xg2", 512, "proj2", "mix", 4), ("xg2_allA", 4096, "upA", "tail"), ("xg2_allB", 4096, "upA", "scores"),
+    ("xn2", 1024, "gatesB", "up3", 4), ("xg2", 512, "gatesB", "mix", 4), ("xg2_allA", 4096, "upA", "tail"), ("xg2_allB", 4096, "upA", "scores"),
     ("xg2_allT", 768, "upA", "tail"), ("xg2_allD", 3328, "qkv3", "proj3"),
     ("row4", 512, "proj2", "proj3", 4), ("hid2", 1024, "proj2", "up3", 4),
     ("part2", 4096, "tail", "up3", 3), ("part2T", 768, "tail", "up3"),
--- a/src/schedule.py
+++ b/src/schedule.py
@@ -98,7 +98,7 @@
     a = project2.run(cx, A, A, 3)
     some(a, 2)
     go(gates.run(cx, B, (6, 0, 1, 2, 4)), a, scan.run(cx, B, [B]), gates.run(cx, C, (5, 6, 0, 1, 2)))
-    up, sent = mlp2.up(cx, A, (3, 4), early=1), scan.run(cx, C, [TAIL, BODY])
+    up, sent = mlp2.up(cx, A, (4, 3), early=1), scan.run(cx, C, [TAIL, BODY])
     some(up, 1)
     some(sent, 1)
     scale = mlp2.row(cx, A)
~~~

The build likely gets past gate_tanh2, since xn2 and xg2 no longer share bytes with gate tiles. The arena likely still fits, as wq3's 12 * 320 * 2 = 7680 bytes left gatesB and 4 * 1024 + 4 * 512 = 6144 enter. The check likely passes.

~~~text
tile_stack_tinyllama_hgrn_minicpm2.py: 42 modules, 1564 lines
E   concourse.bass_interp.DeadlockException: Deadlock detected!
E   Tile p30_3803 (needed by I-3807, InstActivation from src/common/softmax.py:14) is waiting for a slot of tag 'offset=174240 bytes=1312 bufs=1 align_bytes=32' of pool 'arena' (bufs=1); live tiles on the bytes of that tag's free slots: y00_1900, y01_2368, y02_2507.
E   If tiles on the same bytes must be live at the same time, give one of them other bytes, for example with offset= or a larger ring window.
Core 0 deadlocked waiting for tile slot p30_3803 (space=SB, bytes=167936, tag=Some("offset=174240 bytes=1312 bufs=1 align_bytes=32_arena_95")) in I-3807
(cores stuck: [0]; every core's waits and its program are in check.log)
1 failed
~~~

The gates now build; the build stops at p30, which softmax.py line 14 writes, on bytes held by y00, y01 and y02. p3 runs from scores to mix. The diff moved finish1.store behind mixed. The question: at which stage does the y0 buffer end, who reads y0, and where does wd3, fed before the store, begin?

~~~text
$ grep -rnE '\("y0"|"y0"|"y0|Load\("wd3|Load\("wgu3|def store' src
src/minicpm2/plan.py:33:    Load("wgu3", "qkv3", "up3", by_ktiles(KT, 960, 1, lambda ins: [(0, ins["minicpm2_w_gate"]), (480, ins["minicpm2_w_up"])])),
src/minicpm2/plan.py:34:    Load("wd3", "scores", "up3", [([120, 4, 1536], _down)]),
src/schedule.py:17:        "part1A", "y0gA", "y0g sums A", "part1B", "part1C", "y0gB", "y0g sums B", "zA", "y0gC", "y0g sums C", "xg2A",
src/schedule.py:20:    ("xg2D", "xg2 sums D", "m", "y0", "x4", "part2B", "part2D", "y2", "y1AB", "y1C"),
src/common/residual.py:28:def store(cx, name, cols, out, owners, ring):
src/tinyllama/plan.py:15:    ("y0", 512, "upC", "qkv3", 3), ("y0g", 512, "upC", "tail", 3),
src/tinyllama/plan.py:16:    ("y0g_allA", 4096, "upA", "gatesA"), ("y0g_allB", 4096, "upA", "gatesB"), ("y0g_allC", 4096, "upA", "gatesB"),
src/tinyllama/plan.py:62:        "y0g": [("y0g_all", c.name, every, BF16)],
src/tinyllama/plan.py:63:        "y0g sums ": [("sums_all", "y0g" + c.name, [8, c.n], F32)],
src/tinyllama/plan.py:66:EXCHANGES["y0"] = [("dram", "y0", [8, 128, 768], BF16)]
src/tinyllama/finish.py:6:    y = cx.tile("y0", [128, 2, n], BF16, chunk.name)
src/tinyllama/finish.py:8:    residual.gather(cx, chunk, residual.with_gain(cx, chunk, y[:], "hgrn_g_a", "y0g"), "y0g")
src/tinyllama/finish.py:9:    sq = cx.tile("sq", [128, 2, n], BF16, "y0g" + chunk.name)
src/tinyllama/finish.py:12:    residual.send_sums(cx, chunk, "y0g")
src/tinyllama/finish.py:14:def store(cx, bank):
src/tinyllama/finish.py:15:    yield from residual.store(cx, "y0", [cx["y0" + chunk.name] for chunk in ALL], cx.outs[0], 8, (bank,))
src/hgrn/gates.py:4:COLUMNS = {"f0": 0, "u0": 256, "f1u1": 128, "y0": 448, "y1": 512}
src/hgrn/gates.py:9:    x, n = cx["y0g_all" + chunk.name], chunk.n
src/hgrn/gates.py:25:    glu.silu_scaled(cx, ps["y0"][:], row[:], sides[0][:])
src/hgrn/project.py:7:    y = cx["y0" + whole.name][:, :, within(chunk, whole)]
src/hgrn/finish.py:19:def store(cx, chunks, bank):
~~~

finish1 in src/schedule.py line 8 is src/tinyllama/finish.py, whose store runs on new lines 125-128. The question for that file: in which step does store read the y0 tiles?

~~~text
$ cat -n src/tinyllama/finish.py | sed -n '1,40p'
1	from src.common import residual
2	from src.common.chunks import ALL
3	from src.common.ctx import ACT, BF16
4	def reduce(cx, chunk, bank):
5	    nc, n = cx.nc, chunk.n
6	    y = cx.tile("y0", [128, 2, n], BF16, chunk.name)
7	    residual.reduce_received(cx, cx["recv1" + chunk.name], cx["xn1" + chunk.name][:], y[:], (bank,))
8	    residual.gather(cx, chunk, residual.with_gain(cx, chunk, y[:], "hgrn_g_a", "y0g"), "y0g")
9	    sq = cx.tile("sq", [128, 2, n], BF16, "y0g" + chunk.name)
10	    nc.scalar.activation(out=sq[:], in_=y[:], func=ACT.Square)
11	    yield
12	    residual.send_sums(cx, chunk, "y0g")
13	    yield
14	def store(cx, bank):
15	    yield from residual.store(cx, "y0", [cx["y0" + chunk.name] for chunk in ALL], cx.outs[0], 8, (bank,))
~~~

src/tinyllama/plan.py line 15 ends y0 at qkv3; line 15 of finish.py passes all its tiles to residual.store, whose first step, lines 30-35 of residual.py, transposes them. wd3 begins at scores and is fed on line 123, before the store. No proj3 tile of project3 precedes that step on the new lines 125-128. Does the kernel pass with y0 kept to mix?

The message names p30, which needs bytes held by y00, y01 and y02. src/tinyllama/plan.py line 15 ends y0 at qkv3, and src/minicpm2/plan.py line 10 places p3 from scores to mix, so the arena let them share bytes. The change moved finish1.store from the end of hgrn to new lines 125-127 of src/schedule.py, after go(b, scored, mixed) on line 124. The store's first step transposes the three y0 tiles (src/common/residual.py lines 31-35). p3 is written earlier in order, so it waits for y0's release, which waits for a store issued later. That step runs on line 127, before project3 on line 128, so y0 must last to mix.

~~~diff
--- a/src/tinyllama/plan.py
+++ b/src/tinyllama/plan.py
@@ -12,7 +12,7 @@
     ("xg1_allA", 4096, "in", "upA"), ("xg1_allB", 4096, "in", "upB"), ("xg1_allC", 4096, "in", "upC"),
     ("row2", 512, "upA", "upC", 3), ("hid1A", 1536, "upA", "downA"), ("hid1B", 1536, "upB", "downB"), ("hid1C", 1536, "upC", "downB"),
     ("part1", 4096, "downA", "gatesB", 3), ("recv1A", 4096, "upA", "upC"), ("recv1B", 4096, "upA", "gatesA"), ("recv1C", 4096, "upA", "gatesA"),
-    ("y0", 512, "upC", "qkv3", 3), ("y0g", 512, "upC", "tail", 3),
+    ("y0", 512, "upC", "mix", 3), ("y0g", 512, "upC", "tail", 3),
     ("y0g_allA", 4096, "upA", "gatesA"), ("y0g_allB", 4096, "upA", "gatesB"), ("y0g_allC", 4096, "upA", "gatesB"),
 ]
 def _p_major(name, chunk):
~~~

The build likely gets past p30, because y0 no longer shares bytes with tiles that begin at scores or mix. The arena takes 3 * 512 = 1536 more bytes at those two stages and likely still fits. The check likely passes; another lifetime the new order outgrew is the remaining risk.

~~~text
tile_stack_tinyllama_hgrn_minicpm2.py: 42 modules, 1564 lines
Relative error of output 0 in the simulator: 5.338e-03
Relative error of output 1 in the simulator: 7.062e-03
Relative error of output 2 in the simulator: 7.231e-03
1 passed
~~~

The fix was run again with one part left out at a time (lines of the changed kernel):
- src/hgrn/plan.py:13: needed; without it: E   concourse.bass_interp.DeadlockException: Deadlock detected!
- src/schedule.py:101: needed; without it: E   concourse.bass_interp.DeadlockException: Deadlock detected!
- src/tinyllama/plan.py:15: needed; without it: E   concourse.bass_interp.DeadlockException: Deadlock detected!

## Why

The new order in src/schedule.py no longer fitted the stage ranges of the plan files. some(a, 2) allocates xn2, placed from proj2, before gates B allocates gate_tanh, placed to gatesB; the first run names gate_tanh2 waiting on xn20. finish1.store, first stepped after mixed, still reads y0, placed to qkv3, while p3 starts at scores; the second run names p30 waiting on y00, y01 and y02. Leaving out any one of the three repaired lines gave a deadlock again; those printed results name no tile, so bank 3 as the third cause rests on the code. The first try slipped in expecting a pass: y0 still ended at qkv3. In these runs the new order deadlocked with the old range of xn2 and xg2, of y0, or with bank 3 first for up A, and passed with all three changed.

Read before the verdict: src/common/stream.py:1-80, src/schedule.py:1-80, src/hgrn/plan.py:1-60, src/common/arena.py:1-70, src/common/ctx.py:1-70, src/common/exchange.py:1-80, src/hgrn/gates.py:1-75, src/common/weave.py:1-40, src/hgrn/mlp.py:1-70.
